# Will this change to a Trainium2 kernel pass its check?

The kernel runs 3 model parts in a row (commandr, nemotron, minicpmd) on the 8 cores of one Trainium2 chip. It is written with Tile and Bass and kept as a source tree under src/, which a build step joins into one file. The check builds it, runs it in the instruction-level simulator with the race detector on, and compares the outputs with a reference. The source before the change passes.

## The change

~~~diff
--- a/src/minicpmd/stages.py
+++ b/src/minicpmd/stages.py
@@ -11,6 +11,7 @@
     L.rot, L.lat = [None] * 2, [None] * BL
     return L
 def prepare(L):
+    tables.open_tables(L)
     tables.gain_columns(L)
     tables.rope_constants(L)
     tables.new_latent_constants(L)
--- a/src/minicpmd/tables.py
+++ b/src/minicpmd/tables.py
@@ -3,54 +3,48 @@
 from src.common.pe import as_words, copy, in_turn, on_all_partitions, to_columns, transposes
 from src.minicpmd.config import B, BL, C, H, HE, HL, KT, KV, ROT
 from src.minicpmd.loads import ROW_COS, ROW_END, ROW_GC, ROW_SIN
-def _const(L, name, shape, dtype=BF16):
-    t = L.tile(name, shape, dtype, "const")
-    setattr(L, name, t)
-    return t
+def open_tables(L):
+    L.open("const", F32, cs=[P, 2], nsin=[P, 1], mask=[B, N_CORES], m7=[B, 1], cm=[B, KV], sm=[B, ROT], mhalf=[P, BL])
+    L.open("const", gat=[P, KT], gmt=[P, KT], rope=[P, ROT], s4=[P, B], sel4=[B, BL], sel=[B, BL, 64], gcb=[P, C])
+    L.open("const", idp=[P, 2, H])
 def gain_columns(L):
     out = L.bank("ahead", 0, [P, KT, 2])
     to_columns(L.pe, out, [L.gains[:, t::KT] for t in range(KT)], L.const.ident[0:2, 0:2])
-    for n, name in enumerate(("gat", "gmt")):
-        copy(L, "v", _const(L, name, [P, KT])[:], out[:, :, n])
+    for n, gain in enumerate((L.gat, L.gmt)):
+        copy(L, "v", gain[:], out[:, :, n])
 def rope_constants(L):
     v, ident, ones = L.dve, L.const.ident, L.const.ones
     for row in (ROW_COS, ROW_SIN):
         copy(L, "v", L.rows[:, row + 16 : row + 32], L.rows[:, row : row + 16])
     L.rows_everywhere = L.bank("ahead", 1, [P, ROW_END])
     on_all_partitions(L, L.rows_everywhere[:], L.rows[:, 0:ROW_END])
-    cols = L.bank("ahead", 0)
+    cols, q = L.bank("ahead", 0), slice(64, 96)
     for n, row in enumerate((ROW_COS, ROW_SIN)):
-        L.mm(cols[64:96, n : n + 1], L.rows[:, row : row + 32], ones[0:1, 0:1], start=n == 0)
-    cs, nsin, rope = _const(L, "cs", [P, 2], F32), _const(L, "nsin", [P, 1], F32), _const(L, "rope", [P, ROT])
-    q = slice(64, 96)
-    copy(L, "v", cs[q, :], cols[q, 0:2])
-    cos, sin = cs[q, 0:1], cs[q, 1:2]
-    v.tensor_scalar(nsin[q, :], sin, -1.0, None, ALU.mult)
-    v.tensor_scalar(rope[q, :], ident[q, 64:96], cos, None, ALU.mult)
-    v.scalar_tensor_tensor(rope[q, 0:16], ident[q, 80:96], nsin[q, :], rope[q, 0:16], ALU.mult, ALU.add)
-    v.scalar_tensor_tensor(rope[q, 16:32], ident[q, 64:80], sin, rope[q, 16:32], ALU.mult, ALU.add)
+        L.mm(cols[q, n : n + 1], L.rows[:, row : row + 32], ones[0:1, 0:1], start=n == 0)
+    copy(L, "v", L.cs[q, :], cols[q, 0:2])
+    cos, sin, nsin, rope = L.cs[q, 0:1], L.cs[q, 1:2], L.nsin[q, :], L.rope[q, :]
+    v.tensor_scalar(nsin, sin, -1.0, None, ALU.mult)
+    v.tensor_scalar(rope, ident[q, 64:96], cos, None, ALU.mult)
+    v.scalar_tensor_tensor(rope[:, 0:16], ident[q, 80:96], nsin, rope[:, 0:16], ALU.mult, ALU.add)
+    v.scalar_tensor_tensor(rope[:, 16:32], ident[q, 64:80], sin, rope[:, 16:32], ALU.mult, ALU.add)
 def new_latent_constants(L):
-    v, ident = L.dve, L.const.ident
-    mask = _const(L, "mask", [B, N_CORES], F32)
-    sel4 = _const(L, "sel4", [B, BL])
+    v, ident, rows, turned = L.dve, L.const.ident, L.rows_everywhere, slice(KV - ROT, KV)
     small = ident[0:B, 0:B].rearrange("p (r i) -> p r i", i=BL)
-    group_sums(L, mask[:], small)
-    group_sums(L, sel4[:], small.rearrange("p r i -> p i r"))
-    group_sums(L, _const(L, "s4", [P, B])[:], ident[:].rearrange("p (g b) -> p b g", g=4))
-    copy(L, "v", _const(L, "sel", [B, BL, 64])[:], sel4[:].unsqueeze(2).to_broadcast([B, BL, 64]))
-    rows = L.rows_everywhere
+    group_sums(L, L.mask[:], small)
+    group_sums(L, L.sel4[:], small.rearrange("p r i -> p i r"))
+    copy(L, "v", L.sel[:], L.sel4[:].unsqueeze(2).to_broadcast([B, BL, 64]))
+    group_sums(L, L.s4[:], ident[:].rearrange("p (g b) -> p b g", g=4))
+    copy(L, "v", L.idp[:], ident[:].rearrange("p (s m) -> p s m", s=2)[:, :, 0:H])
     cos, sin = rows[0:B, ROW_COS : ROW_COS + ROT], rows[0:B, ROW_SIN : ROW_SIN + ROT]
-    minus, cm, sm = _const(L, "m7", [B, 1], F32), _const(L, "cm", [B, KV], F32), _const(L, "sm", [B, ROT], F32)
-    m7 = mask[:, N_CORES - 1 : N_CORES]
-    v.memset(cm[:], 1.0)
-    v.tensor_scalar(minus[:], m7, -1.0, None, ALU.mult)
-    v.tensor_scalar(cm[:, KV - ROT :], cos, -1.0, m7, ALU.add, ALU.mult)
-    v.tensor_scalar(cm[:, KV - ROT :], cm[:, KV - ROT :], 1.0, None, ALU.add)
-    v.tensor_scalar(sm[:, 0:16], sin[:, 0:16], minus[:], None, ALU.mult)
-    v.tensor_scalar(sm[:, 16:32], sin[:, 0:16], m7, None, ALU.mult)
-    copy(L, "v", _const(L, "gcb", [P, C])[:], rows[:, ROW_GC : ROW_GC + C])
-    copy(L, "v", _const(L, "idp", [P, 2, H])[:], ident[:].rearrange("p (s m) -> p s m", s=2)[:, :, 0:H])
-    v.memset(_const(L, "mhalf", [P, BL], F32)[:], -0.5)
+    m7 = L.mask[:, N_CORES - 1 : N_CORES]
+    v.memset(L.cm[:], 1.0)
+    v.tensor_scalar(L.m7[:], m7, -1.0, None, ALU.mult)
+    v.tensor_scalar(L.cm[:, turned], cos, -1.0, m7, ALU.add, ALU.mult)
+    v.tensor_scalar(L.cm[:, turned], L.cm[:, turned], 1.0, None, ALU.add)
+    v.tensor_scalar(L.sm[:, 0:16], sin[:, 0:16], L.m7[:], None, ALU.mult)
+    v.tensor_scalar(L.sm[:, 16:32], sin[:, 0:16], m7, None, ALU.mult)
+    copy(L, "v", L.gcb[:], rows[:, ROW_GC : ROW_GC + C])
+    v.memset(L.mhalf[:], -0.5)
 def transpose_w_uk(L):
     L.open_planned("wukt")
     for c in range(2):
~~~

## Review

The diff replaces one-by-one constant tiles with three L.open calls made at the start of prepare. What does src/minicpmd/tables.py hold before the change?

~~~text
$ cat -n src/minicpmd/tables.py | sed -n '1,80p'
1	from src.common.base import ALU, BF16, F32, N_CORES, P
2	from src.common.consts import group_sums
3	from src.common.pe import as_words, copy, in_turn, on_all_partitions, to_columns, transposes
4	from src.minicpmd.config import B, BL, C, H, HE, HL, KT, KV, ROT
5	from src.minicpmd.loads import ROW_COS, ROW_END, ROW_GC, ROW_SIN
6	def _const(L, name, shape, dtype=BF16):
7	    t = L.tile(name, shape, dtype, "const")
8	    setattr(L, name, t)
9	    return t
10	def gain_columns(L):
11	    out = L.bank("ahead", 0, [P, KT, 2])
12	    to_columns(L.pe, out, [L.gains[:, t::KT] for t in range(KT)], L.const.ident[0:2, 0:2])
13	    for n, name in enumerate(("gat", "gmt")):
14	        copy(L, "v", _const(L, name, [P, KT])[:], out[:, :, n])
15	def rope_constants(L):
16	    v, ident, ones = L.dve, L.const.ident, L.const.ones
17	    for row in (ROW_COS, ROW_SIN):
18	        copy(L, "v", L.rows[:, row + 16 : row + 32], L.rows[:, row : row + 16])
19	    L.rows_everywhere = L.bank("ahead", 1, [P, ROW_END])
20	    on_all_partitions(L, L.rows_everywhere[:], L.rows[:, 0:ROW_END])
21	    cols = L.bank("ahead", 0)
22	    for n, row in enumerate((ROW_COS, ROW_SIN)):
23	        L.mm(cols[64:96, n : n + 1], L.rows[:, row : row + 32], ones[0:1, 0:1], start=n == 0)
24	    cs, nsin, rope = _const(L, "cs", [P, 2], F32), _const(L, "nsin", [P, 1], F32), _const(L, "rope", [P, ROT])
25	    q = slice(64, 96)
26	    copy(L, "v", cs[q, :], cols[q, 0:2])
27	    cos, sin = cs[q, 0:1], cs[q, 1:2]
28	    v.tensor_scalar(nsin[q, :], sin, -1.0, None, ALU.mult)
29	    v.tensor_scalar(rope[q, :], ident[q, 64:96], cos, None, ALU.mult)
30	    v.scalar_tensor_tensor(rope[q, 0:16], ident[q, 80:96], nsin[q, :], rope[q, 0:16], ALU.mult, ALU.add)
31	    v.scalar_tensor_tensor(rope[q, 16:32], ident[q, 64:80], sin, rope[q, 16:32], ALU.mult, ALU.add)
32	def new_latent_constants(L):
33	    v, ident = L.dve, L.const.ident
34	    mask = _const(L, "mask", [B, N_CORES], F32)
35	    sel4 = _const(L, "sel4", [B, BL])
36	    small = ident[0:B, 0:B].rearrange("p (r i) -> p r i", i=BL)
37	    group_sums(L, mask[:], small)
38	    group_sums(L, sel4[:], small.rearrange("p r i -> p i r"))
39	    group_sums(L, _const(L, "s4", [P, B])[:], ident[:].rearrange("p (g b) -> p b g", g=4))
40	    copy(L, "v", _const(L, "sel", [B, BL, 64])[:], sel4[:].unsqueeze(2).to_broadcast([B, BL, 64]))
41	    rows = L.rows_everywhere
42	    cos, sin = rows[0:B, ROW_COS : ROW_COS + ROT], rows[0:B, ROW_SIN : ROW_SIN + ROT]
43	    minus, cm, sm = _const(L, "m7", [B, 1], F32), _const(L, "cm", [B, KV], F32), _const(L, "sm", [B, ROT], F32)
44	    m7 = mask[:, N_CORES - 1 : N_CORES]
45	    v.memset(cm[:], 1.0)
46	    v.tensor_scalar(minus[:], m7, -1.0, None, ALU.mult)
47	    v.tensor_scalar(cm[:, KV - ROT :], cos, -1.0, m7, ALU.add, ALU.mult)
48	    v.tensor_scalar(cm[:, KV - ROT :], cm[:, KV - ROT :], 1.0, None, ALU.add)
49	    v.tensor_scalar(sm[:, 0:16], sin[:, 0:16], minus[:], None, ALU.mult)
50	    v.tensor_scalar(sm[:, 16:32], sin[:, 0:16], m7, None, ALU.mult)
51	    copy(L, "v", _const(L, "gcb", [P, C])[:], rows[:, ROW_GC : ROW_GC + C])
52	    copy(L, "v", _const(L, "idp", [P, 2, H])[:], ident[:].rearrange("p (s m) -> p s m", s=2)[:, :, 0:H])
53	    v.memset(_const(L, "mhalf", [P, BL], F32)[:], -0.5)
54	def transpose_w_uk(L):
55	    L.open_planned("wukt")
56	    for c in range(2):
57	        out, blocks = L.bank("ahead", c, [HE, HL, P], BF16), [L.wuk[:, c, HE * h : HE * h + HE] for h in range(HL)]
58	        transposes(L.pe, out, blocks, L.const.ident[:])
59	        copy(L, in_turn("va", c), as_words(L.wukt[:, :, c, :]), as_words(out[:]))
~~~

The file shows the constants made by _const through L.tile, and group_sums writing mask, sel4 and s4. What does src/minicpmd/stages.py hold, namely what L is and in which order prepare and the later stages run?

~~~text
$ cat -n src/minicpmd/stages.py | sed -n '1,80p'
1	from src.common.base import N_CORES, P
2	from src.common.pe import warm
3	from src.common.program import Layer
4	from src.minicpmd import ffn, keys, loads, mix, newpos, queries, tables
5	from src.minicpmd.attention import open_attention, receive_queries
6	from src.minicpmd.config import B, BL, D, HL, KT, KV, NB, ROW, WARM
7	from src.minicpmd.plan import make_plan
8	SEMS = 6
9	def open_layer(program, ins, out):
10	    L = Layer(program, "minicpmd", ins, out, make_plan())
11	    L.rot, L.lat = [None] * 2, [None] * BL
12	    return L
13	def prepare(L):
14	    tables.gain_columns(L)
15	    tables.rope_constants(L)
16	    tables.new_latent_constants(L)
17	    tables.transpose_w_uk(L)
18	def received(L):
19	    L.open(None, qrecv=[B, HL * ROW], kvrecv=[B, KV], mrecv=[P, 640], x2t=[P, KT, B], precv=[P, N_CORES, NB])
20	    L.zeros(None, orow=[B, D])
21	    return L.qrecv, L.kvrecv, L.mrecv, L.x2t, L.precv, L.orow
22	def make_queries(L):
23	    queries.open_queries(L)
24	    queries.transpose_x(L)
25	    warm(L, WARM["FRONT"], L.banks[7])
26	    queries.rms_of_x(L)
27	    q = queries.open_projection(L)
28	    q.add(range(0, 10), slice(0, B))
29	    queries.rms_to_columns(L)
30	    queries.project_new_latent(L)
31	    queries.send_new_latent(L)
32	    q.add(range(10, KT), slice(0, B))
33	    queries.queries_to_sbuf(L)
34	    queries.absorb_w_uk(L)
35	    queries.send_queries(L)
36	    queries.own_slice(L)
37	def first_keys(L):
38	    keys.open_keys(L)
39	    newpos.open_new_position(L)
40	    keys.rot_transposes(L, 0)
41	    keys.rot_evacuations(L, 0, "va")
42	    warm(L, WARM["ROPE_KEYS"], L.banks[6])
43	    keys.early_latents(L, 0, ((2, 3), (4, 5)))
44	    newpos.new_latent_rows(L)
45	    warm(L, WARM["LATENTS"], L.banks[0])
46	    keys.early_latents(L, 1, ((0, 1), (2, 3)))
47	    newpos.new_latent(L)
48	    keys.rot_transposes(L, 1)
49	def attention(L):
50	    zeros = L.qe[:].rearrange("p k i m -> p (k i m)")
51	    busy = warm(L, WARM["QUERIES"], L.banks[2], rhs=zeros)
52	    open_attention(L)
53	    first, second = L.pairs
54	    thin = lambda bank: warm(L, WARM["THIN"], L.banks[bank])
55	    receive_queries(L, busy)
56	    thin(2)
57	    keys.rot_evacuations(L, 1, "aa")
58	    newpos.new_latent_values(L)
59	    first.rope_scores(range(4))
60	    first.scores(0)
61	    first.scores(1)
62	    newpos.new_latent_columns(L)
63	    keys.latents(L, 2, 0, (4, 5), "aa")
64	    thin(6)
65	    first.scores(2)
66	    newpos.new_scores(L)
67	    first.scores(3)
68	    keys.latents(L, 2, 1, (6, 7), "aa")
69	    first.negated_max()
70	    thin(4)
71	    keys.latents(L, 3, 0, (4, 5), "av")
72	    thin(6)
73	    keys.latents(L, 3, 1, (6, 7), "av")
74	    for g in range(4):
75	        first.exponentials(g)
76	    first.new_exponential()
77	    second.rope_scores(range(4))
78	    for g in range(4):
79	        second.scores(g)
80	    first.weights((0, 1), (0, 1), "aa")
~~~

L is a Layer from src/common/program.py, and prepare runs gain_columns, rope_constants, new_latent_constants and transpose_w_uk. What do Layer.open, Layer.tile, bank and open_planned do in src/common/program.py, and how does the first argument of open choose a place?

~~~text
$ cat -n src/common/program.py | sed -n '1,80p'
1	from src.common.arena import Arena, Ring, nbytes
2	from src.common.base import BF16, F32, P
3	from src.common.consts import Consts
4	from src.common.exchange import Exchange
5	from src.common.order import Signals
6	from src.common.pe import as_words
7	from src.common.stream import Load, Stream
8	class Program:
9	    def __init__(self, tc, ctx):
10	        self.tc, self.nc = tc, tc.nc
11	        sbuf = ctx.enter_context(tc.sbuf_pool(name="sbuf", bufs=1))
12	        psum = ctx.enter_context(tc.psum_pool(name="psum", bufs=1))
13	        ctx.enter_context(tc.manual_schedule())
14	        self.arena = Arena(sbuf, psum)
15	        self.stream, self.signals, self.exchange = Stream(tc), Signals(tc), Exchange(tc)
16	        self.const = Consts(self.arena, tc.nc)
17	class Layer:
18	    def __init__(self, program, name, ins, out, plan):
19	        self.tc, self.nc, self.arena = program.tc, program.nc, program.arena
20	        self.stream, self.signals, self.exchange = program.stream, program.signals, program.exchange
21	        self.const, self.plan, self.out = program.const, plan, out
22	        self.ins = {k.removeprefix(name + "_"): v for k, v in ins.items() if k.startswith(name + "_")}
23	        self.pe, self.act, self.dve, self.pool = self.nc.tensor, self.nc.scalar, self.nc.vector, self.nc.gpsimd
24	    def tile(self, name, shape, dtype=BF16, band=None):
25	        at = self.plan.offset(name) if band is None else self.plan.bands[band].take(nbytes(shape, dtype))
26	        return self.arena.tile(name, shape, at, dtype)
27	    def open(self, band, dtype=BF16, **shapes):
28	        for name, shape in shapes.items():
29	            setattr(self, name, self.tile(name, shape, dtype, band))
30	    def open_planned(self, *names):
31	        self.open(None, **{name: self.plan.shapes[name] for name in names})
32	    def zeros(self, band, dtype=BF16, **shapes):
33	        self.open(band, dtype, **shapes)
34	        for name, shape in shapes.items():
35	            tile = getattr(self, name)[:]
36	            self.pool.memset(as_words(tile) if dtype == BF16 and shape[-1] % 2 == 0 else tile, 0.0)
37	    def ring(self, band, size, count):
38	        return Ring(self.arena, self.plan.bands[band], size, count)
39	    def bank(self, name, n=0, shape=(P, 512), dtype=F32):
40	        return self.arena.bank(self.plan.bank(name, n), f"{name}{n}", shape, dtype)
41	    def keep_banks(self):
42	        self.banks = [self.arena.bank(n, f"bank{n}") for n in range(8)]
43	    def kept(self, use, n=0, dtype=F32):
44	        bank = self.banks[self.plan.bank(use, n)]
45	        return bank[:] if dtype == F32 else bank[:].bitcast(dtype)
46	    def fetch(self, name, *sources, band=None, row=None):
47	        shape = list(sources[0].shape)
48	        if len(sources) == 1:
49	            tile = self.tile(name, shape, band=band)
50	            return Load(tile, (tile[:], sources[0]), row=row)
51	        tile = self.tile(name, [shape[0], len(sources), *shape[1:]], band=band)
52	        return Load(tile, *((tile[:, n], source) for n, source in enumerate(sources)), row=row)
53	    def mm(self, out, lhsT, rhs, start=False):
54	        return self.pe.matmul(out, lhsT=lhsT, rhs=rhs, start=start, stop=True, skip_group_check=True)
~~~

Layer.tile, when given a band, takes bytes from plan.bands[band] in call order. Hazards: const overflowing or covering a neighbour after the reorder, alignment, vector order. How does src/minicpmd/plan.py place the const band?

~~~text
$ cat -n src/minicpmd/plan.py | sed -n '1,80p'
1	from src.common.arena import START, Band, Plan, band, nbytes, places, span
2	from src.common.base import N_CORES, P
3	from src.minicpmd.config import B, BL, C, D, FL, HE, HL, KT, KV, NB, ROW, WD_CHUNKS, WQ_CHUNKS
4	QUERY = (
5	    ("wkv", [P, KT, KV]), ("wuk", [P, 2, HL * HE]), ("wukt", [HE, HL, 2, P]), ("qsend", [B, HL * ROW]),
6	    ("kvsend", [B, KV]), ("xt", [P, KT, B]),
7	)
8	FFN = (
9	    ("mixt", [P, 5, 4, B]), ("x2s", [B, KT, B]), ("h2t", [P, KT, B]), ("sq2", [P, KT, B]), ("psend", [P, N_CORES, NB]),
10	)
11	BANKS = {
12	    "ahead": (0, 7),
13	    "x_t": (0, 1), "rms": 7, "w_kv": 2, "q": 6, "absorbed": (0, 1), "turned": 7,
14	    "rot": (0, 5), "new": (6, 7), "new_columns": 7, "new_scores": 7, "received": (4, 0, 1),
15	    "scores": (0, 1, 2, 3, 4, 5, 6, 7),
16	    "mixed": (0, 1, 2), "mix_t": (7, 0, 1, 3, 4), "w_o": (2, 6), "x2_t": (3, 4),
17	    "gate_up": 5, "squares": 7, "hidden": (0, 1, 3, 4), "shares": (2, 7, 0), "out": 6,
18	}
19	LATENT = 8192
20	SENT_AT = 1536
21	QUERIES = 3072
22	def make_plan():
23	    at, middle = {}, band("middle")
24	    queries = middle.cut(sum((b - a) * 960 + 64 for a, b in WQ_CHUNKS))
25	    at |= {"kt1": queries.start, "kt2": queries.start + LATENT, "wdr": queries.start}
26	    for n, (a, b) in enumerate(WQ_CHUNKS):
27	        at[f"wq{n}"] = queries.take((b - a) * 960 + 64)
28	    latents = middle.cut(BL * LATENT).start
29	    at |= places(latents, LATENT, [f"lat{i}" for i in range(BL)])
30	    at |= {f"wd{n}": latents + 2 * D * a for n, (a, _) in enumerate(WD_CHUNKS)}
31	    at |= places(latents + 2 * D * 5, D, ["wdl0", "wdl1"])
32	    at |= places(middle.cut(4096).start, 2048, ["rot0", "rot1"])
33	    projection = middle.cut(sum(nbytes(shape) for _, shape in QUERY))
34	    for tiles in (QUERY, FFN):
35	        place = projection.over()
36	        at |= {name: place.take(nbytes(shape)) for name, shape in tiles}
37	    at["wuv"] = middle.take(4 * C * 10)
38	    keys = middle.take(LATENT)
39	    at |= {name: keys for name in ("gains", "sqjunk", "kt0", "kt3", "mixrow")}
40	    at |= {"rott": middle.take(4096), "mrecv": middle.take(1280)}
41	    at |= places(START["x"], 4 * FL * 5, ["wg0", "wg1", "wg2"]) | {"wg3": START["part"]}
42	    at |= {"wo": START["recv"], "pm": START["recv"] + 12800}
43	    rest = span("u", "rest")
44	    sizes = {"x": 6144, "orow": 2 * D, "qrecv": 2 * HL * ROW, "kvrecv": 2 * KV}
45	    at |= {name: rest.take(size) for name, size in sizes.items()}
46	    state, small = band("early"), band("small")
47	    queries = state.cut(QUERIES)
48	    small.take(SENT_AT)
49	    at |= places(small.cut(2560).start, 1280, ["x2t", "precv"])
50	    bands = {"queries": queries, "ffn": Band(queries.start, QUERIES - 640), "state": state}
51	    bands |= {"weights": small.cut(5120), "const": small}
52	    return Plan(at, bands, BANKS, dict(QUERY + FFN))
~~~

plan.py gives const as what is left of the small band after line 48's SENT_AT, 2560 for x2t and precv, and 5120 for weights. How does src/common/arena.py define band sizes, take, alignment, nbytes and tile, and does it test overflow?

~~~text
$ cat -n src/common/arena.py | sed -n '1,80p'
1	from src.common.base import BF16, F32, P
2	SIZES = {
3	    "shared": 1024, "early": 9216, "small": 11776, "part": 8192, "lent": 10240, "recv": 18432, "u": 9984, "rest": 4704,
4	    "middle": 90112, "x": 12288, "high": 36864,
5	}
6	START = {name: sum(list(SIZES.values())[:n]) for n, name in enumerate(SIZES)}
7	TOP = sum(SIZES.values())
8	GRAIN = 32
9	BANK = 2048
10	def nbytes(shape, dtype=BF16):
11	    size = 2 if dtype == BF16 else 4
12	    for n in shape[1:]:
13	        size *= n
14	    return -(-size // GRAIN) * GRAIN
15	class Band:
16	    def __init__(self, start, size):
17	        self.start, self.end, self.free = start, start + size, start
18	    def take(self, size):
19	        at = self.free
20	        self.free += -(-size // GRAIN) * GRAIN
21	        assert self.free <= self.end, f"bytes {self.start} .. {self.end} are full: {self.free}"
22	        return at
23	    def cut(self, size):
24	        return Band(self.take(size), size)
25	    def over(self):
26	        return Band(self.start, self.end - self.start)
27	def band(name):
28	    return Band(START[name], SIZES[name])
29	def span(first, last, skip=0):
30	    start = START[first] + skip
31	    return Band(start, START[last] + SIZES[last] - start)
32	class Ring:
33	    def __init__(self, arena, where, size, count):
34	        self.pool, self.count, self.at = arena.sbuf, count, where.take(count * nbytes([P, size // 2]))
35	    def tile(self, name, shape, dtype=BF16):
36	        return self.pool.tile(shape, dtype, name=name, tag=f"ring{self.at}", bufs=self.count, offset=self.at)
37	class Arena:
38	    def __init__(self, sbuf, psum):
39	        self.sbuf, self.psum = sbuf, psum
40	    def tile(self, name, shape, at, dtype=BF16):
41	        assert at + nbytes(shape, dtype) <= TOP, name
42	        return self.sbuf.tile(shape, dtype, name=name, offset=at)
43	    def bank(self, k, name, shape=(P, 512), dtype=F32):
44	        return self.psum.tile(list(shape), dtype, name=name, offset=BANK * k)
45	def places(start, step, names):
46	    return {name: start + step * n for n, name in enumerate(names)}
47	class Plan:
48	    def __init__(self, at, bands, banks, shapes=None):
49	        self.at, self.bands, self.banks, self.shapes = at, bands, banks, shapes or {}
50	        self.unused = {*at, *banks}
51	    def offset(self, name):
52	        self.unused.discard(name)
53	        return self.at[name]
54	    def bank(self, use, n):
55	        self.unused.discard(use)
56	        banks = self.banks[use]
57	        return banks[n % len(banks)] if isinstance(banks, tuple) else banks
58	    def check(self):
59	        assert not self.unused, f"in the plan, but not used: {sorted(self.unused)}"
~~~

Sizes round to 32 bytes and take only asserts the end, so with the same shapes and dtypes the sum is unchanged. Const starts 1536 + 2560 + 5120 = 9216 into small, over which other layers' tiles may lie. What does src/main.py call, and which layers does it show?

~~~text
$ cat -n src/main.py | sed -n '1,80p'
1	from contextlib import ExitStack
2	from src.common.program import Program
3	from src.commandr.config import input_shard_spec as commandr_spec
4	from src.minicpmd.config import input_shard_spec as minicpmd_spec
5	from src.nemotron.config import input_shard_spec as nemotron_spec
6	from src.schedule import run
7	SPECS = {"commandr": commandr_spec, "nemotron": nemotron_spec, "minicpmd": minicpmd_spec}
8	def input_shard_spec():
9	    return {f"{layer}_{name}": axes for layer, spec in SPECS.items() for name, axes in spec().items()}
10	def tile_stack_commandr_nemotron_minicpmd_kernel(tc, ins, outs):
11	    with ExitStack() as ctx:
12	        run(Program(tc, ctx), ins, outs)
~~~

main.py calls run from src/schedule.py and shows the layers commandr, nemotron and minicpmd, not where prepare stands. In src/schedule.py, what precedes and follows the minicpmd prepare?

~~~text
$ cat -n src/schedule.py | sed -n '1,80p'
1	from src.commandr import stages as commandr
2	from src.commandr.output import Collect
3	from src.minicpmd import loads as minicpmd_loads
4	from src.minicpmd import stages as minicpmd
5	from src.minicpmd.config import B
6	from src.minicpmd.ffn import store as store_minicpmd
7	from src.nemotron import loads as nemotron_loads
8	from src.nemotron import stages as nemotron
9	from src.nemotron.config import D, UP_FIRST
10	from src.nemotron.finish import open_outputs
11	from src.nemotron.finish import store as store_nemotron
12	def run(program, ins, outs):
13	    exchange, stream = program.exchange, program.stream
14	    c = commandr.open_layer(program, ins, outs[0])
15	    n = nemotron.open_layer(program, ins, outs[1])
16	    m = minicpmd.open_layer(program, ins, outs[2])
17	    commandr.load_front(c)
18	    commandr.project_inputs(c)
19	    commandr.load_middle(c)
20	    commandr.hidden_and_attention(c)
21	    collect = Collect(c, n.x)
22	    nemotron.prepare(n)
23	    early = [step for step in collect.steps if collect.needed_next(step)]
24	    with exchange.block("output", collect.sems, collect.outs):
25	        for before, step in zip([None, *collect.steps], collect.steps):
26	            collect.compute(step)
27	            if before in early:
28	                collect.finish(before)
29	        collect.store_next()
30	        stream.run("projections", nemotron_loads.k_q_v(n))
31	        stream.run("first", nemotron_loads.out_proj(n) + nemotron_loads.up_proj(n, UP_FIRST))
32	        nemotron.first_norm(n)
33	        for step in collect.steps[len(early) :]:
34	            collect.finish(step)
35	        collect.to_root()
36	    collect.store_rest()
37	    nemotron.attend(n)
38	    nemotron.project_and_share(n)
39	    nemotron.hidden(n)
40	    stream.run("front", minicpmd_loads.front(m))
41	    m.x = m.tile("x", [B, D])
42	    with exchange.block("sums", nemotron.SEMS + minicpmd.SEMS, (*open_outputs(n), m.x, *minicpmd.received(m))):
43	        def beside_last_exchange():
44	            stream.run("cache", minicpmd_loads.cache(m), exchange.sends_into(n.recv[2]))
45	            minicpmd.prepare(m)
46	        nemotron.down_and_sum(n, beside_last_exchange, m.x, B)
47	        m.keep_banks()
48	        store_nemotron(n)
49	        stream.run("gate_up", minicpmd_loads.gate_up(m))
50	        minicpmd.make_queries(m)
51	        minicpmd.first_keys(m)
52	        minicpmd.attention(m)
53	        minicpmd.output_projection(m)
54	        minicpmd.feed_forward(m)
55	    store_minicpmd(m)
56	    for layer in (c, n, m):
57	        layer.plan.check()
~~~

schedule.py lines 42-46 show prepare running inside nemotron.down_and_sum, before store_nemotron, so nemotron tiles may still lie under const while open_tables runs. Which nemotron bands does src/nemotron/plan.py lay over small, and where do its tiles end?

~~~text
$ cat -n src/nemotron/plan.py | sed -n '1,80p'
1	from src.common.arena import START, Band, Plan, band, places, span
2	from src.nemotron.config import DOWN_CUTS, FF_T, HEADS, UP_FIRST, UP_SECOND, UP_THIRD
3	ROW = 8192
4	UP_AT = ROW - 4608
5	DOWN = 18432
6	KEEP = 7296
7	BANKS = {
8	    "c_row": 6, "turn": (0, 1, 2, 3, 4, 5, 6), "bias": 7, "angles": 3, "rstd": 3, "rep1": 0,
9	    "k": 7, "q": (5, 6, 4), "v": 2, "gain_k": 1, "gain_q": 7, "gain_v": 3, "k_rot": 2, "v_t": 3,
10	    "scores": (1, 0, 7), "mixed": (5, 6, 3), "warm_attention": 2, "c": 4, "gains2": 3, "x2": (3, 4, 6), "sums": 5,
11	    "warm_out": 7,
12	    "up": (0, 1, 2, 5, 6), "totals": 7, "rep2": 4, "gain_up": 3, "warm_up": 6,
13	    "down0": (3, 4, 7, 0), "down1": (2, 5, 6, 1), "down2": (3, 4, 7, 0, 2, 5, 6, 1),
14	    "residual": (2, 5), "reduce": (6, 1, 2, 5, 3, 4), "warm_down": 7,
15	}
16	def make_plan():
17	    middle, high = START["middle"], START["high"]
18	    qkv = ["wk0", "wk1", *(f"wq{k}" for k in range(6)), "wv0", "wv1"]
19	    at = places(middle, ROW, qkv) | places(middle, ROW, [f"x2_all{n}" for n in range(3)])
20	    at |= {"rows2": middle + 3 * ROW} | places(middle + 4 * ROW, 768, [f"relu{n}" for n in range(3)])
21	    row = 0
22	    for n, lo, hi in UP_FIRST + UP_SECOND + UP_THIRD:
23	        at[f"wu{n}_{lo}"] = middle + ROW * row + UP_AT
24	        row += hi - lo == 2
25	    at |= {"wu0_4": middle + 10 * ROW, "wu0_5": START["rest"]}
26	    for g, start in enumerate((high, high + DOWN, START["part"])):
27	        at |= {f"wd{g}{lo}": start + 2048 * lo for lo in DOWN_CUTS[g][:-1]}
28	    at |= places(START["recv"], 6144, [f"wo{h}" for h in range(HEADS)])
29	    at |= places(START["recv"], 3072, [f"{name}{n}" for name in ("part", "recv") for n in range(3)])
30	    at |= places(START["x"], 3072, [f"mix_all{h}" for h in range(HEADS)])
31	    at |= {"every": START["x"], "x0": START["x"], "x1": START["x"] + 6144, "u": START["u"], "h2": START["u"]}
32	    attend = span("early", "small", KEEP)
33	    late = attend.over()
34	    at |= places(late.cut(384 * FF_T).start, 384, [f"hid{f}" for f in range(FF_T)])
35	    return Plan(at, {"keep": Band(START["early"], KEEP), "attend": attend, "late": late, "lent": band("lent")}, BANKS)
~~~

nemotron/plan.py lines 32-34 lay attend and late from early plus 7296 to the end of small, so late tiles and const may share bytes. Which nemotron lines take from late, open hid tiles, or set FF_T and TH?

~~~text
$ grep -rnE 'late|hid|FF_T =|TH =|"attend"|^T =|T, |beside' src/nemotron
src/nemotron/stages.py:8:from src.nemotron.config import HEADS, KT, NO, T, TH, UP_SECOND, UP_THIRD, XB, XC, D
src/nemotron/stages.py:48:def hidden(L):
src/nemotron/stages.py:56:def down_and_sum(L, beside, next_x, next_rows):
src/nemotron/stages.py:71:    beside()
src/nemotron/norm1.py:4:from src.nemotron.config import C_COLS, D, EPS, KT, N_DVE, ON_ACT, T, TH, XB, XC
src/nemotron/norm1.py:29:    L.u = L.tile("u", [128, KT, 208])
src/nemotron/norm1.py:34:    for j0 in range(0, KT, 2):
src/nemotron/config.py:2:T = 192
src/nemotron/config.py:9:FF_T = FF // N_CORES // 128
src/nemotron/config.py:13:TH = 96
src/nemotron/config.py:23:UP_FIRST, UP_SECOND = ((0, 0, 2),), ((0, 2, 4), (0, 4, 5))
src/nemotron/norm2.py:4:from src.nemotron.config import D, EPS, FF_T, KT, NO, T, TH
src/nemotron/norm2.py:7:    to_columns(L.pe, out, [L.gb2_rows[:, i, :] for i in range(2)], L.const.ident[0:KT, 0:KT])
src/nemotron/norm2.py:37:    L.rows2 = L.tile("rows2", [128, FF_T, T])
src/nemotron/norm2.py:38:    for k in range(0, FF_T, 3):
src/nemotron/tables.py:5:from src.nemotron.config import FF_T, MASKED, ROT, T, TH
src/nemotron/tables.py:18:        diagonal(L.nc, t[0:ROT, :], ROT, hi)
src/nemotron/tables.py:19:        diagonal(L.nc, t[ROT : 2 * ROT, :], 0, lo)
src/nemotron/tables.py:27:    L.angles = Angles(L, "lent", TH, T // TH, ROT, neighbours=False)
src/nemotron/tables.py:30:    L.open("attend", rope_base=[128, 2, T])
src/nemotron/tables.py:34:    out = L.bank("angles", shape=[2 * ROT, 2, T // TH, TH], dtype=BF16)
src/nemotron/tables.py:36:        L.angles.by_head_dim("a", c, L.rope_base[0 : 2 * ROT, c, :], out[:, c])
src/nemotron/tables.py:41:    L.open("attend", rope_t=[128, 2, T])
src/nemotron/plan.py:1:from src.common.arena import START, Band, Plan, band, places, span
src/nemotron/plan.py:2:from src.nemotron.config import DOWN_CUTS, FF_T, HEADS, UP_FIRST, UP_SECOND, UP_THIRD
src/nemotron/plan.py:33:    late = attend.over()
src/nemotron/plan.py:34:    at |= places(late.cut(384 * FF_T).start, 384, [f"hid{f}" for f in range(FF_T)])
src/nemotron/plan.py:35:    return Plan(at, {"keep": Band(START["early"], KEEP), "attend": attend, "late": late, "lent": band("lent")}, BANKS)
src/nemotron/finish.py:5:from src.nemotron.config import NO, T, TH
src/nemotron/finish.py:12:    L.x2_mine = L.tile("x2_mine", [128, 3, T], band="late")
src/nemotron/finish.py:16:    L.resid = L.tile("resid", [TH, 2, 3, 128], band="late")
src/nemotron/attention.py:2:from src.common.pe import accumulate, copy, side_by_side, warm
src/nemotron/attention.py:4:from src.nemotron.config import HEADS, KT, LATE_V, T, TH, TP
src/nemotron/attention.py:11:        self.mx, self.rs, self.ri = (L.tile(f"{n}{h}", [TH, 3], F32, "attend") for n in ("mx", "rs", "ri"))
src/nemotron/attention.py:12:        self.q = L.tile(f"q{h}", [128, 2, TP], band="attend")
src/nemotron/attention.py:13:        self.p = L.tile(f"p{h}", [128, 2, TP], band="attend")
src/nemotron/attention.py:16:        self.pts = L.tile(f"pts{h}", [128, 3, TH], band="attend")
src/nemotron/attention.py:21:        accumulate(L.pe, self.s[:, 0:3:2], [(L.const.ident[:], L.mask[:])], last=False)
src/nemotron/attention.py:30:            accumulate(L.pe, self.s[:, b], products, first=False)
src/nemotron/attention.py:51:        accumulate(L.pe, out[:, 0:T], [(L.v[:, 0, :], pts[:, 0:2, :].rearrange("p i t -> p (i t)"))], last=False)
(78 lines in all)
~~~

finish.py lines 12 and 16 take x2_mine, 3*192*2 = 1152 bytes, and resid, 2*3*128*2 = 1536 bytes, from late after the hid tiles. FF_T sets where late starts after hid, and nemotron/config.py line 9 gives it as FF over N_CORES over 128. What is FF in src/nemotron/config.py?

~~~text
$ cat -n src/nemotron/config.py | sed -n '1,40p'
1	from src.common.base import EIGHT_WAY, N_CORES
2	T = 192
3	D = 3072
4	ROT = 32
5	HEADS = 3
6	FF = 9216
7	KT = D // 128
8	NO = 3
9	FF_T = FF // N_CORES // 128
10	EPS = 1e-5
11	SCORE_SCALE = 0.088388348
12	MASKED = -(2.0**100)
13	TH = 96
14	TP = T + 128 - TH
15	C_COLS = 128
16	XB = 2
17	XC = KT // XB
18	ON_ACT = (1, 4, 7, 9, 11)
19	N_DVE = 4
20	LATE = 4
21	LATE_V = 6
22	LATE_UP = 2
23	UP_FIRST, UP_SECOND = ((0, 0, 2),), ((0, 2, 4), (0, 4, 5))
24	UP_THIRD = ((0, 5, 6), (0, 6, 8)) + tuple((n, r, r + 2) for n in (1, 2) for r in range(0, N_CORES, 2))
25	DOWN_CUTS = ((0, 3, 6, 9), (0, 3, 6, 9), (0, 3, 6, 8, 9))
26	def input_shard_spec():
27	    cols = (None, EIGHT_WAY)
28	    return {**{k: cols for k in ("w_q", "w_k", "w_v", "w_o", "w_up")}, "w_down": (EIGHT_WAY, None)}
~~~

The const shapes use names from src/minicpmd/config.py that are not printed yet. Which values do B, BL, C, H, KT, KV and ROT have there?

~~~text
$ cat -n src/minicpmd/config.py | sed -n '1,40p'
1	from src.common.base import EIGHT_WAY
2	B = 32
3	BL = 4
4	D = 2560
5	KT = 20
6	HL = 5
7	H = 40
8	HQ = 96
9	HE = 64
10	ROT = 32
11	C = 256
12	ROW = C + ROT
13	KV = 36
14	ST = 16
15	NL = 320
16	FL = 800
17	KT_F = 6
18	REM = 32
19	NB = 80
20	EPS = 1e-6
21	SCALE = 0.102062073
22	WQ_CHUNKS = ((0, 14), (14, 20))
23	WG_CHUNKS = ((0, 5), (5, 10), (10, 15), (15, 20))
24	WD_CHUNKS = ((0, 2), (2, 4), (4, 5))
25	FRONT_ROW, MIX_ROW, X2_ROW, DOWN_ROW = 2048, 4096, 2048, 5120
26	WARM = dict(
27	    FRONT=9, ROPE_KEYS=2, LATENTS=1, QUERIES=4, THIN=1, TAIL=1, BEFORE_FETCH=10, MIX=9, X2=31, ACTIVATION=4, SHARES=6
28	)
29	def input_shard_spec():
30	    cols, rows = (None, EIGHT_WAY), (EIGHT_WAY, None)
31	    split = {k: cols for k in ("w_q", "w_kv", "w_o", "w_gate", "w_up")}
32	    cache = {k: (EIGHT_WAY, None, None) for k in ("lat_past", "rot_past")}
33	    return {**split, **cache, "w_uk": (None, EIGHT_WAY, None), "w_down": rows}
~~~

FF_T is 9216/8/128 = 9, so the hid tiles end 7296 + 9*384 = 10752 from early, below const at 9216 + 9216 = 18432. With B, BL, KT, KV, C, H as printed, const takes 1920 of 2560 bytes. Where does src/minicpmd/loads.py place L.rows, L.gains and other loads?

~~~text
$ cat -n src/minicpmd/loads.py | sed -n '1,60p'
1	from src.common.base import P
2	from src.common.stream import Load
3	from src.minicpmd.config import (
4	    C, D, DOWN_ROW, FL, FRONT_ROW, KT_F, MIX_ROW, ROT, WD_CHUNKS, WG_CHUNKS, WQ_CHUNKS, X2_ROW,
5	)
6	ROW_GC = 0
7	ROW_COS = ROW_GC + C
8	ROW_SIN = ROW_COS + 32
9	ROW_END = ROW_SIN + 32
10	def _row(ap):
11	    return ap.rearrange("(o n) -> o n", o=1)
12	def _by_partition(ap):
13	    return ap.rearrange("(p t) n -> p (t n)", p=P)
14	def front(L):
15	    ins = L.ins
16	    L.open(None, gains=[2, D])
17	    L.open("const", rows=[1, ROW_END])
18	    vectors = [(L.rows[:, at : at + 16], ins[n][:, :]) for at, n in ((ROW_COS, "cos"), (ROW_SIN, "sin"))]
19	    vectors.append((L.rows[:, ROW_GC : ROW_GC + C], _row(ins["g_c"])))
20	    gains = Load(L.gains, *((L.gains[n : n + 1], _row(ins[k])) for n, k in enumerate(("g_a", "g_m"))))
21	    w_uk = L.fetch("wuk", ins["w_uk"].rearrange("(p k) h e -> p k (h e)", p=P))
22	    w_kv = L.fetch("wkv", ins["w_kv"].rearrange("(p t) n -> p t n", p=P))
23	    L.wuk, L.wkv = w_uk.tile, w_kv.tile
24	    return [gains, Load(L.rows, *vectors), w_uk, w_kv, *_query_weights(L)]
25	def _query_weights(L):
26	    wq, loads = _by_partition(L.ins["w_q"]), []
27	    L.wq = [L.tile(f"wq{n}", [P, (b - a) * 480 + 32]) for n, (a, b) in enumerate(WQ_CHUNKS)]
28	    for t, (a, b) in zip(L.wq, WQ_CHUNKS):
29	        L.dve.memset(t[:, (b - a) * 480 :], 0.0)
30	        loads.append(Load(t, (t[:, 0 : (b - a) * 480], wq[:, a * 480 : b * 480]), row=FRONT_ROW))
31	    return loads
32	def _latents(L, i):
33	    load = L.fetch(f"lat{i}", L.ins["lat_past"].rearrange("b (p t) c -> b p (t c)", p=P)[i], row=FRONT_ROW)
34	    L.lat[i] = load.tile[:].rearrange("p (t c) -> p t c", c=C)
35	    return load
36	def _rot(L, pair):
37	    load = L.fetch(f"rot{pair}", L.ins["rot_past"][2 * pair : 2 * pair + 2].rearrange("b (p t) r -> (b p) (t r)", t=32))
38	    L.rot[pair] = load.tile[:].rearrange("p (t r) -> p t r", r=ROT)
39	    return load
40	def cache(L):
41	    loads = [_rot(L, 0), _latents(L, 0), _latents(L, 1), _rot(L, 1), _latents(L, 2), _latents(L, 3)]
42	    w_uv = L.fetch("wuv", L.ins["w_uv"].rearrange("(p k) h e -> p k h e", p=P))
43	    w_o = L.fetch("wo", L.ins["w_o"].rearrange("(j q c) n -> q j (c n)", j=4, c=5))
44	    L.wuv, L.wo = w_uv.tile, w_o.tile[:].rearrange("q j (c n) -> q j c n", c=5)
45	    return loads + [w_uv, w_o]
46	def gate_up(L):
47	    rows, sizes = [_by_partition(L.ins[name]) for name in ("w_gate", "w_up")], (None, None, MIX_ROW, X2_ROW)
48	    loads = []
49	    for n, (a, b) in enumerate(WG_CHUNKS):
50	        loads.append(L.fetch(f"wg{n}", *(w[:, a * FL : b * FL] for w in rows), row=sizes[n]))
51	    L.wg = [load.tile[:].rearrange("p j (t n) -> p j t n", n=FL) for load in loads]
52	    return loads
53	def down(L):
54	    w = L.ins["w_down"]
55	    rest, flat = L.fetch("wdr", w[KT_F * P :, :]), _by_partition(w[0 : KT_F * P, :])
56	    sizes = (DOWN_ROW, DOWN_ROW, None)
57	    loads = [L.fetch(f"wd{n}", flat[:, a * D : b * D], row=sizes[n]) for n, (a, b) in enumerate(WD_CHUNKS)]
58	    halves = [L.fetch(f"wdl{n}", flat[:, (KT_F - 1) * D + D // 2 * n :][:, 0 : D // 2]) for n in range(2)]
59	    L.wdr, L.wdl = rest.tile, [load.tile for load in halves]
60	    L.wd = [load.tile[:].rearrange("p (t n) -> p t n", n=D) for load in loads]
~~~

loads.py line 17 takes rows, 320*2 = 640 bytes, from const first, so 640 + 1920 = 2560 fills it exactly in both orders. Does the changed kernel build, run without a race and match the reference?

## Verdict

1. The change opens the constants of tables.py in one batch at the start of prepare, in another order, and moves the copy into idp ahead of the memset of cm and the copy into sel ahead of the sum into s4; the copy into gcb still follows the writes of sm.
2. Memory: plan.py lines 46-51 leave const 11776 - 1536 - 2560 - 5120 = 2560 bytes. rows takes 640 (loads.py line 17); the constants take 1920 in either order, every size a multiple of 32. Shapes and dtypes are unchanged, so const fills exactly.
3. Neighbours: const starts 18432 bytes from early. Attend tiles may reach const, but attend runs before prepare (schedule.py lines 37, 45). Older users hidden from Tile in those bytes were not all traced: open, judged unlikely.
4. Order: sel still follows sel4, cm and sm follow mask, and each sign of m7 is kept. gcb still reads bank 7 before transpose_w_uk, which stands later in prepare, rewrites it.
5. Counts: the diff touches no semaphore or queue.
6. BF16 in tables.py line 1 stays in use in transpose_w_uk (line 57 of the old listing). The weightiest risk is step 3's placement, and the sum closes its overflow. The kernel likely passes.

Forecast: passes.

## The check

~~~text
tile_stack_commandr_nemotron_minicpmd.py: 50 modules, 2532 lines
Relative error of output 0 in the simulator: 4.200e-03
Relative error of output 1 in the simulator: 7.810e-03
Relative error of output 2 in the simulator: 8.596e-03
1 passed
~~~

## What the pass rests on

The run passed with relative errors of 4.200e-03, 7.810e-03 and 8.596e-03, so the kernel built and matched. The change moved the copy into sel to stand directly after the sum into sel4. Which exact lines of the changed src/minicpmd/tables.py hold that order?

~~~text
$ cat -n src/minicpmd/tables.py | sed -n '1,50p'
1	from src.common.base import ALU, BF16, F32, N_CORES, P
2	from src.common.consts import group_sums
3	from src.common.pe import as_words, copy, in_turn, on_all_partitions, to_columns, transposes
4	from src.minicpmd.config import B, BL, C, H, HE, HL, KT, KV, ROT
5	from src.minicpmd.loads import ROW_COS, ROW_END, ROW_GC, ROW_SIN
6	def open_tables(L):
7	    L.open("const", F32, cs=[P, 2], nsin=[P, 1], mask=[B, N_CORES], m7=[B, 1], cm=[B, KV], sm=[B, ROT], mhalf=[P, BL])
8	    L.open("const", gat=[P, KT], gmt=[P, KT], rope=[P, ROT], s4=[P, B], sel4=[B, BL], sel=[B, BL, 64], gcb=[P, C])
9	    L.open("const", idp=[P, 2, H])
10	def gain_columns(L):
11	    out = L.bank("ahead", 0, [P, KT, 2])
12	    to_columns(L.pe, out, [L.gains[:, t::KT] for t in range(KT)], L.const.ident[0:2, 0:2])
13	    for n, gain in enumerate((L.gat, L.gmt)):
14	        copy(L, "v", gain[:], out[:, :, n])
15	def rope_constants(L):
16	    v, ident, ones = L.dve, L.const.ident, L.const.ones
17	    for row in (ROW_COS, ROW_SIN):
18	        copy(L, "v", L.rows[:, row + 16 : row + 32], L.rows[:, row : row + 16])
19	    L.rows_everywhere = L.bank("ahead", 1, [P, ROW_END])
20	    on_all_partitions(L, L.rows_everywhere[:], L.rows[:, 0:ROW_END])
21	    cols, q = L.bank("ahead", 0), slice(64, 96)
22	    for n, row in enumerate((ROW_COS, ROW_SIN)):
23	        L.mm(cols[q, n : n + 1], L.rows[:, row : row + 32], ones[0:1, 0:1], start=n == 0)
24	    copy(L, "v", L.cs[q, :], cols[q, 0:2])
25	    cos, sin, nsin, rope = L.cs[q, 0:1], L.cs[q, 1:2], L.nsin[q, :], L.rope[q, :]
26	    v.tensor_scalar(nsin, sin, -1.0, None, ALU.mult)
27	    v.tensor_scalar(rope, ident[q, 64:96], cos, None, ALU.mult)
28	    v.scalar_tensor_tensor(rope[:, 0:16], ident[q, 80:96], nsin, rope[:, 0:16], ALU.mult, ALU.add)
29	    v.scalar_tensor_tensor(rope[:, 16:32], ident[q, 64:80], sin, rope[:, 16:32], ALU.mult, ALU.add)
30	def new_latent_constants(L):
31	    v, ident, rows, turned = L.dve, L.const.ident, L.rows_everywhere, slice(KV - ROT, KV)
32	    small = ident[0:B, 0:B].rearrange("p (r i) -> p r i", i=BL)
33	    group_sums(L, L.mask[:], small)
34	    group_sums(L, L.sel4[:], small.rearrange("p r i -> p i r"))
35	    copy(L, "v", L.sel[:], L.sel4[:].unsqueeze(2).to_broadcast([B, BL, 64]))
36	    group_sums(L, L.s4[:], ident[:].rearrange("p (g b) -> p b g", g=4))
37	    copy(L, "v", L.idp[:], ident[:].rearrange("p (s m) -> p s m", s=2)[:, :, 0:H])
38	    cos, sin = rows[0:B, ROW_COS : ROW_COS + ROT], rows[0:B, ROW_SIN : ROW_SIN + ROT]
39	    m7 = L.mask[:, N_CORES - 1 : N_CORES]
40	    v.memset(L.cm[:], 1.0)
41	    v.tensor_scalar(L.m7[:], m7, -1.0, None, ALU.mult)
42	    v.tensor_scalar(L.cm[:, turned], cos, -1.0, m7, ALU.add, ALU.mult)
43	    v.tensor_scalar(L.cm[:, turned], L.cm[:, turned], 1.0, None, ALU.add)
44	    v.tensor_scalar(L.sm[:, 0:16], sin[:, 0:16], L.m7[:], None, ALU.mult)
45	    v.tensor_scalar(L.sm[:, 16:32], sin[:, 0:16], m7, None, ALU.mult)
46	    copy(L, "v", L.gcb[:], rows[:, ROW_GC : ROW_GC + C])
47	    v.memset(L.mhalf[:], -0.5)
48	def transpose_w_uk(L):
49	    L.open_planned("wukt")
50	    for c in range(2):
~~~

The file shows open_tables and the moved lines, so a swap would read a tile before its first write. Which lines of docs/trainium-docs/programming-models/02-tile.md say what Tile or the simulator does with such a read?

~~~text
$ grep -rnE 'uninitiali|unwritten|never written|before it is written|before.*first write|not written|potentially conflicting' docs/trainium-docs/programming-models
(nothing)
~~~

The grep over the programming-models pages found no line on a read before a first write. Which lines of lib/concourse carry the message about uninitialized bytes or potentially conflicting tensors, and do they concern the build or the run?

~~~text
$ grep -rnE 'otentially conflicting|[Uu]ninitiali[sz]ed|read before|never written|no writer' lib/concourse
(library or docs, not printed)
~~~

The grep pointed to timeline_sim.py line 176 and bass_interp_rust.pyi line 453, where an uninitialized-read check of the simulator is on by default; it showed no build message. With the copy into sel set ahead of the sum into sel4, does the kernel fail, and at the build or in the run?

The change moved the copy into sel, which must stay behind group_sums into sel4: both run on vector, so lines 34 and 35 of src/minicpmd/tables.py fix the order. With the two lines swapped, the copy reads sel4 before its first write, although open_tables has already given the tile its address. Those bytes likely hold older data of another tensor or nothing. Opening alone guards no contents, so the kernel should fail with a bad read in the simulator.

~~~diff
--- a/src/minicpmd/tables.py
+++ b/src/minicpmd/tables.py
@@ -31,8 +31,8 @@
     v, ident, rows, turned = L.dve, L.const.ident, L.rows_everywhere, slice(KV - ROT, KV)
     small = ident[0:B, 0:B].rearrange("p (r i) -> p r i", i=BL)
     group_sums(L, L.mask[:], small)
+    copy(L, "v", L.sel[:], L.sel4[:].unsqueeze(2).to_broadcast([B, BL, 64]))
     group_sums(L, L.sel4[:], small.rearrange("p r i -> p i r"))
-    copy(L, "v", L.sel[:], L.sel4[:].unsqueeze(2).to_broadcast([B, BL, 64]))
     group_sums(L, L.s4[:], ident[:].rearrange("p (g b) -> p b g", g=4))
     copy(L, "v", L.idp[:], ident[:].rearrange("p (s m) -> p s m", s=2)[:, :, 0:H])
     cos, sin = rows[0:B, ROW_COS : ROW_COS + ROT], rows[0:B, ROW_SIN : ROW_SIN + ROT]
~~~

The build likely succeeds and the run stops at the copy into sel with a bad read of sel4, reported as uninitialized or potentially conflicting, on the workers; the race detector reports nothing.

~~~text
tile_stack_commandr_nemotron_minicpmd.py: 50 modules, 2532 lines
E   concourse.bass_interp.WorkerFailure: Worker process crashed during simulation: 1 (exit code 1), 2 (exit code 1), 3 (exit code 1), 4 (exit code 1), 5 (exit code 1), 6 (exit code 1), 7 (exit code 1), 8 (exit code 1)
E   Worker 1 raised RuntimeError: Attempt to read data for sbuf tensor sel4_4735 (id: 398) accessed memory that's potentially conflicting with
E     - k_rot_3090 (debug: Some(OpDebugInfo(OpDebugInfoData { op_name: None, tensorizer_id: None, filename: Some("tile_stack_commandr_nemotron_minicpmd.py"), lineno: Some(57), bass_funcname: Some("common_arena__Arena.tile"), kernel_name: Some("test_tile_stack_commandr_nemotron_minicpmd:timed_kernel"), 
E    [len(self.mem_ids) = 471]
E   caused by RuntimeError: in instruction I-4775: OpDebugInfo(OpDebugInfoData { op_name: None, tensorizer_id: None, filename: Some("tile_stack_commandr_nemotron_minicpmd.py"), lineno: Some(284), bass_funcname: Some("common_pe__copy"), kernel_name: Some("test_tile_stack_commandr_nemotron_minicpmd:timed_kernel"), 
E   (The other workers' errors are in this exception's `raised`, and on stderr.)
1 failed
~~~

## Why

In src/minicpmd/tables.py the change opens the same constants, with unchanged shapes and dtypes, at the start of prepare and in another order. They take 1920 bytes beside the 640 of rows, which fills the 2560 bytes that plan.py leaves to const. The moved copy into sel still follows the group_sums into sel4, and the changed kernel passed. With those two lines swapped, the kernel failed in the run: worker 1 reported the read of sel4 in copy as potentially conflicting with k_rot. That bears out the write-before-read order for sel4; the runs do not isolate the new offsets or the other moved writes. In these runs, the copy into sel held where the sum into sel4 came first and failed where sel4 was opened but not yet written.

Read before the verdict: src/minicpmd/tables.py:1-80, src/minicpmd/stages.py:1-80, src/common/program.py:1-80, src/minicpmd/plan.py:1-80, src/common/arena.py:1-80, src/main.py:1-80, src/schedule.py:1-80, src/nemotron/plan.py:1-80, src/nemotron/config.py:1-40, src/minicpmd/config.py:1-40, src/minicpmd/loads.py:1-60.
